# Will this change to a Trainium2 kernel pass its check?

The kernel runs 3 model parts in a row (ast, sdxl, stablelm) on the 8 cores of one Trainium2 chip. It is written with Tile and Bass and kept as a source tree under src/, which a build step joins into one file. The check builds it, runs it in the instruction-level simulator with the race detector on, and compares the outputs with a reference. The source before the change passes.

## The change

~~~diff
--- a/src/common/attend.py
+++ b/src/common/attend.py
@@ -8,14 +8,21 @@
     def after_unit(u):
         ex.drain("k", "q", "v")
         k.act.wait(nc.gpsimd, k.act.at)
-        ex.send("mix", mix_plan(heads, u, p.mixT, p.mix_in))
+        last = u == len(heads.units) - 1
+        ex.send("mix", mix_plan(heads, u, p.mixT, p.mix_in), ends=(lambda d: f"mixl{d}") if last else None)
     ready_qk = [p.got["k"], p.got["q"], (k.pool, p.ones), (k.act, k.act.at)]
     ex.sent("mix").wait(nc.scalar, ex.sent("mix").at)
     if before:
         before()
     k.warm(3 if before else 10, k.arena.banks[7])
     att.run(ready_qk, [p.got["v"]], after_unit)
-    p.got["mix"] = ex.got("mix", 8 * heads.slots)
+    p.got["mix"] = ex.got("mix", 8 * (heads.slots - 1))
+    marks = {d: ex.got(f"mixl{d}", 1) for d in range(8)}
+    for eng, ds in ((nc.scalar, (0, 1, 2, 3)), (nc.vector, (4, 5)), (nc.gpsimd, (6, 7))):
+        for d in ds:
+            marks[d][0].wait(eng, marks[d][1])
+    for d in range(8):
+        marks[d][0].wait(nc.tensor, marks[d][1])
     if after:
         after()
     else:
~~~

## Review

The diff alone shows the mix sends of the last unit moved to eight semaphores named mixl0 to mixl7. How does src/common/attend.py build the sends and the waits around this change?

~~~text
$ cat -n src/common/attend.py | sed -n '1,60p'
1	from src.common.dims import ACTF, ALU, AXIS, BF16, HEAD, P, SCALE, UNIT
2	from src.common.heads import mix_plan
3	V_COLS = HEAD + 2
4	def attend(k, p, heads, window, before=None, after=None):
5	    ex, nc = k.exchange, k.nc
6	    att = Attention(k, heads, p)
7	    k.stream.window(window, p.got["v"])
8	    def after_unit(u):
9	        ex.drain("k", "q", "v")
10	        k.act.wait(nc.gpsimd, k.act.at)
11	        ex.send("mix", mix_plan(heads, u, p.mixT, p.mix_in))
12	    ready_qk = [p.got["k"], p.got["q"], (k.pool, p.ones), (k.act, k.act.at)]
13	    ex.sent("mix").wait(nc.scalar, ex.sent("mix").at)
14	    if before:
15	        before()
16	    k.warm(3 if before else 10, k.arena.banks[7])
17	    att.run(ready_qk, [p.got["v"]], after_unit)
18	    p.got["mix"] = ex.got("mix", 8 * heads.slots)
19	    if after:
20	        after()
21	    else:
22	        nc.scalar.preload_act_table(ACTF.Gelu_apprx_tanh)
23	    k.warm(4 if after else 8, k.arena.banks[5])
24	class Attention:
25	    def __init__(self, k, heads, p):
26	        self.k, self.h = k, heads
27	        self.Q, self.K, self.V, self.mixT, self.PT, self.mixn = p.Q, p.K, p.V, p.mixT, p.PT, p.mixn
28	        b = k.arena.banks
29	        self.s_banks, self.t_banks, self.a_bank, self.r_bank = b[0:2], [b[2:4], b[4:6]], b[6], b[7]
30	        self.nm2, self.nmb, self.recs = p.maxima
31	        self.row_marks, self.t_marks, self.norm_marks = {}, {}, {}
32	    def run(self, ready_qk, ready_v, after_unit):
33	        nc = self.k.nc
34	        self.ready_v, self.after_unit = ready_v, after_unit
35	        for tally, mark in ready_qk:
36	            tally.wait(nc.tensor, mark)
37	        last = len(self.h.units) - 1
38	        steps = [(u, tb, half) for u in range(last + 1) for tb in range(3) for half in range(2)]
39	        def scores(n, warm=0):
40	            for s in steps[:n]:
41	                self.score(*s)
42	                self.k.warm(warm, self.a_bank, P)
43	            del steps[:n]
44	        scores(6, warm=1)
45	        self.row(0)
46	        scores(2)
47	        lag = None
48	        for u in range(last + 1):
49	            for j in range(3):
50	                self.probs(u, j)
51	                scores(1 if (u, j) > (0, 0) else 2)
52	                if lag is not None:
53	                    self.values(*lag)
54	                lag = (u, j)
55	                if j == 1 and u < last:
56	                    self.row(u + 1)
57	                if j == 2 and u > 0:
58	                    self.turn(u - 1)
59	                scores(1)
60	        self.values(*lag)
~~~

The lines showed that attend sends mix per unit and stores in p.got["mix"] what ex.got returns for 8 * heads.slots, with its reader not yet shown. Where are ex.send, sent, got and drain defined and used across src/?

~~~text
$ grep -rnE '\.send\(|\.sent\(|\.got\(|\.drain\(|got\[|ends=|class |mix_plan|\.units|\.slots' src
src/sdxl/self_attention.py:20:    k.stream.window(13, p.got["pair_a"])
src/sdxl/self_attention.py:22:    for tally, mark in [*p.h_ready, p.got["pair_a"]]:
src/sdxl/self_attention.py:32:    tally, mark = p.got["mix"]
src/sdxl/self_attention.py:35:    ex.sent("y0").wait(nc.vector, ex.sent("y0").at)
src/sdxl/layer.py:22:    k.exchange.send("y1", lambda me, to: [(p.y1[:, :], y1_all[me * OWN : (me + 1) * OWN, :])] if to == 0 else [])
src/sdxl/layer.py:23:    k.exchange.got("y1", CORES)
src/sdxl/mlp.py:63:    k.exchange.send("sums", lambda me, to: moves, distances=(slot,), ends=lambda d: f"sums{d}")
src/sdxl/mlp.py:66:    got = {slot: ex.got(f"sums{slot}", 1) for slot in (3, 2, 1)}
src/sdxl/mlp.py:73:            tally, mark = got[slot]
src/sdxl/plan.py:23:class Plan:
src/sdxl/memory.py:65:    k.exchange.send("memory", lambda me, to: key_moves(p, me) + value_moves(p, me))
src/sdxl/memory.py:66:    p.got["memory"] = k.exchange.got("memory", 8)
src/sdxl/memory.py:82:    tally, mark = p.got["memory"]
src/sdxl/cross_attention.py:15:    memory.send(k, p)
src/sdxl/cross_attention.py:111:    tally, mark = p.got["memory"]
src/sdxl/cross_attention.py:116:    k.exchange.sent("mix").wait(nc.vector, k.exchange.sent("mix").at)
src/schedule.py:60:        k.exchange.drain()
src/common/norm.py:2:class NormBuffers:
src/common/arena.py:87:class Arena:
src/common/core.py:7:class Core:
src/common/stream.py:7:class Entry:
src/common/stream.py:14:class HalfEntry(Entry):
src/common/stream.py:19:class Side:
src/common/stream.py:22:class Stream:
src/common/mlp.py:3:class Norm:
src/common/mlp.py:7:class Mlp:
src/common/mlp.py:16:    out, sent = buffer[:, 0], ex.sent(c.groups[-1][1])
src/common/mlp.py:25:        ex.drain(*c.lands_on)
src/common/mlp.py:29:    ex.send(c.groups[-1][1], to_slot, distances=list(names), ends=lambda d: names[d])
src/common/mlp.py:31:        p.got[name] = ex.got(name, sum(1 for s in slots if s))
src/common/mlp.py:43:        tally, mark = p.got[got]
src/common/tally.py:1:class Tally:
src/common/tally.py:17:class Slot:
src/common/consts.py:12:class Columns:
src/common/exchange.py:6:class Exchange:
src/common/exchange.py:18:    def send(self, name, plan, distances=range(CORES), ends=None):
src/common/exchange.py:40:                self.nc.gpsimd.remote_dma_fused(transfers, local_sem=self.sent(name).sem)
src/common/exchange.py:48:                    self.nc.gpsimd.sem_inc(self.sent(name).sem, max(counts))
src/common/exchange.py:49:        self.sent(name).expect(counts.pop())
src/common/exchange.py:51:        self.send(name, lambda me, to: [(src, slot(me))], distances=(2, 4, 6, 1), ends=lambda d: f"{name}{d}")
(99 lines in all)
~~~

The grep pointed to src/common/exchange.py as the class with send, sent, got and drain. How does send choose the remote semaphore with ends, how are counts kept, and what does got return?

~~~text
$ cat -n src/common/exchange.py | sed -n '1,80p'
1	from concourse import bass
2	from src.common.chip import ARMS, ENGINES, FAR, NEAR, place_of, rank_of
3	from src.common.dims import CORES
4	from src.common.tally import Tally
5	PORTS = 32
6	class Exchange:
7	    def __init__(self, k):
8	        self.k, self.nc = k, k.nc
9	        self.arrivals, self.departures = {}, {}
10	    def arrived(self, name):
11	        if name not in self.arrivals:
12	            self.arrivals[name] = Tally(self.k.tc, f"arrived_{name}")
13	        return self.arrivals[name]
14	    def sent(self, name):
15	        if name not in self.departures:
16	            self.departures[name] = Tally(self.k.tc, f"sent_{name}")
17	        return self.departures[name]
18	    def send(self, name, plan, distances=range(CORES), ends=None):
19	        ends = ends or (lambda d: name)
20	        for d in distances:
21	            self.arrived(ends(d))
22	        counts, idle = set(), []
23	        for arm in self.nc.gpsimd.switch_core_id(n=ARMS):
24	            me = rank_of(arm)
25	            transfers = []
26	            for mask, group in ((NEAR, range(0, 4)), (FAR, range(4, 8))):
27	                pieces = []
28	                for d in distances:
29	                    if d not in group:
30	                        continue
31	                    moves = plan(me, me ^ d)
32	                    end = dict(write_sem=self.arrived(ends(d)).sem, **place_of(arm, me ^ d))
33	                    moves = [m for src, dst in moves for m in cut(src, dst)]
34	                    if mask == FAR:
35	                        moves = moves[len(moves) // 2 :] + moves[: len(moves) // 2]
36	                    pieces += [([src], [bass.Dst(dst, **end)]) for src, dst in moves]
37	                if pieces:
38	                    transfers.append(bass.RemoteDMATransfer(dma_engine_mask=mask, pieces=pieces))
39	            if transfers:
40	                self.nc.gpsimd.remote_dma_fused(transfers, local_sem=self.sent(name).sem)
41	                counts.add(ENGINES * len(transfers))
42	            else:
43	                idle.append(rank_of(arm))
44	        assert len(counts) == 1, (name, counts)
45	        if idle:
46	            for arm in self.nc.gpsimd.switch_core_id(n=ARMS):
47	                if rank_of(arm) in idle:
48	                    self.nc.gpsimd.sem_inc(self.sent(name).sem, max(counts))
49	        self.sent(name).expect(counts.pop())
50	    def spread(self, name, src, slot, eng):
51	        self.send(name, lambda me, to: [(src, slot(me))], distances=(2, 4, 6, 1), ends=lambda d: f"{name}{d}")
52	        copy, tally = (eng.tensor_copy, self.k.dve) if eng is self.nc.vector else (eng.copy, self.k.act)
53	        for arm in eng.switch_core_id(n=ARMS):
54	            copy(slot(rank_of(arm)), src).then_inc(tally.sem, 1)
55	        marks = [(tally, tally.expect(1)), self.got(f"{name}1", 1)]
56	        for d in (2, 4, 6):
57	            tally, mark = self.got(f"{name}{d}", 1)
58	            marks.append((tally, mark))
59	            tally.wait(self.nc.gpsimd, mark)
60	            self.send(f"{name}_on", lambda me, to, d=d: [(slot(me ^ d), slot(me ^ d))], distances=(1,))
61	        return marks + [self.got(f"{name}_on", 3)]
62	    def reached(self, eng, marks, halfway):
63	        tally, mark = marks[2]
64	        tally.wait(eng, mark)
65	        halfway()
66	        for tally, mark in marks:
67	            tally.wait(eng, mark)
68	    def got(self, name, senders):
69	        return self.arrived(name), self.arrived(name).expect(ENGINES * senders)
70	    def drain(self, *names):
71	        for name, tally in self.departures.items():
72	            if not names or name in names:
73	                tally.wait(self.nc.gpsimd, tally.at)
74	def cut(src, dst):
75	    side = dst if "SB" in str(dst.space) else src
76	    first, n = side.start_partition(), side.shape[0]
77	    edges = [0] + [e for e in range(1, n) if (first + e) % PORTS == 0] + [n]
78	    return [(src[a:z], dst[a:z]) for a, z in zip(edges, edges[1:])]
~~~

The lines showed that ends picks the arrival tally per distance and got expects ENGINES per sender. How does Tally in src/common/tally.py allocate semaphores, count and wait?

~~~text
$ cat -n src/common/tally.py | sed -n '1,60p'
1	class Tally:
2	    def __init__(self, tc, name):
3	        self.sem = tc.alloc_semaphore(name)
4	        self.at = 0
5	        self.seen = {}
6	    def tick(self, ins, by=1):
7	        ins.then_inc(self.sem, by)
8	        self.at += by
9	        return self.at
10	    def expect(self, by):
11	        self.at += by
12	        return self.at
13	    def wait(self, eng, mark):
14	        if mark > self.seen.get(eng.engine, 0):
15	            eng.wait_ge(self.sem, mark)
16	            self.seen[eng.engine] = mark
17	class Slot:
18	    def __init__(self, ap):
19	        self.ap = ap
20	        self.credits = []
21	    def claim(self, eng):
22	        for tally, mark in self.credits:
23	            tally.wait(eng, mark)
24	        self.credits = []
25	    def give(self, tally, mark=None):
26	        self.credits.append((tally, tally.at if mark is None else mark))
~~~

The lines showed that Tally.wait is an at-least wait and that self.seen skips repeats per engine. How does src/common/heads.py turn heads.units into pieces, and is every destination given moves in the last unit?

~~~text
$ cat -n src/common/heads.py | sed -n '1,80p'
1	from src.common.dims import CORES, HALF, HEAD, OWN, P, TOKENS, UNIT
2	class Heads:
3	    def __init__(self, full, runs):
4	        self.full, self.slots, self.runs = full, full + 1, runs
5	        self.halves = [[h for first, n in half for h in range(first, first + n)] for half in runs]
6	        for rank in range(CORES):
7	            assert {self.half(self.head(rank, s)) for s in range(self.slots)} == {0, 1}
8	        self.units = [(f, 2 * f * UNIT + h * UNIT, range(4 * h, 4 * h + 4)) for f in range(full) for h in (0, 1)]
9	        self.units.append((full, 2 * full * UNIT, range(CORES)))
10	    def head(self, rank, slot):
11	        return CORES * slot + rank if slot < self.full else CORES * slot + rank // 2
12	    def half(self, head):
13	        return 0 if head in self.halves[0] else 1
14	    def made_by(self, me, to):
15	        mine = self.halves[me % 2]
16	        return [(s, mine.index(self.head(to, s))) for s in range(self.slots) if self.head(to, s) in mine]
17	    def queries(self, rank, slot):
18	        return (0, OWN) if slot < self.full else (rank % 2 * HALF, HALF)
19	    def mix_col(self, slot):
20	        return TOKENS if slot == 2 else 0
21	    def mix_rows(self, slot):
22	        return slice(HEAD, P) if slot == 1 else slice(0, HEAD)
23	def rows_of(head):
24	    return slice(head % 2 * HEAD, head % 2 * HEAD + HEAD)
25	def token_runs(rank, first=0, count=OWN, at=None):
26	    start = OWN * rank + first if at is None else at
27	    out, done = [], 0
28	    while done < count:
29	        chunk, p = divmod(start + done, P)
30	        n = min(count - done, P - p)
31	        out.append((first + done, n, chunk, p))
32	        done += n
33	    return out
34	def k_plan(h, kT, K):
35	    def plan(me, to):
36	        out = []
37	        for s, i in h.made_by(me, to):
38	            for group, rank in enumerate((me, me ^ 1)):
39	                src = kT[rows_of(i), i // 2, group * OWN : (group + 1) * OWN]
40	                out.append((src, K[0:HEAD, s, OWN * rank : OWN * (rank + 1)]))
41	        return out
42	    return plan
43	def q_plan(h, qT, Q):
44	    def plan(me, to):
45	        out = []
46	        for s, i in h.made_by(me, to):
47	            first, n = h.queries(to, s)
48	            for group, rank in enumerate((me, me ^ 1)):
49	                at, col = group * OWN + first, 2 * s * UNIT + n * rank
50	                out.append((qT[rows_of(i), i // 2, at : at + n], Q[0:HEAD, col : col + n]))
51	        return out
52	    return plan
53	def v_plan(h, v, V):
54	    def plan(me, to):
55	        out = []
56	        for s, i in h.made_by(me, to):
57	            col = (HEAD + 2) * s
58	            for group, rank in enumerate((me, me ^ 1)):
59	                for row, n, chunk, p in token_runs(rank):
60	                    out.append((v[row : row + n, group, i * HEAD : (i + 1) * HEAD], V[p : p + n, chunk, col : col + HEAD]))
61	        return out
62	    return plan
63	def mix_plan(h, unit, mixT, mix_in):
64	    slot, _, ranks = h.units[unit]
65	    def plan(me, to):
66	        if to not in ranks:
67	            return []
68	        head, (first, n) = h.head(me, slot), h.queries(me, slot)
69	        at = h.mix_col(slot) + n * to
70	        return [(mixT[h.mix_rows(slot), at : at + n], mix_in[rows_of(head), head // 2, first : first + n])]
71	    return plan
~~~

The lines showed that units carry four ranks for full slots and all ranks in the last unit. That file holds the plan of moves, not who consumes the arrivals. What does src/sdxl/self_attention.py wait for, on which engine, and does that wait now name a lower mark of mix?

~~~text
$ cat -n src/sdxl/self_attention.py | sed -n '1,60p'
1	from src.common.dims import ALU
2	from src.common.mlp import Norm, share
3	from src.common.qkv import Split, kqv
4	from src.common.residual import project
5	from src.sdxl.config import CHUNKS, EPS, HEADS, PIECES, WIDTH
6	WRAP = 768
7	def qkv(k, p, y0, pieces):
8	    cols = p.cols
9	    norm = Norm(
10	        CHUNKS,
11	        EPS,
12	        lambda c: cols.get("g_a", c),
13	        lambda c: cols.get("b_a", c),
14	        on_act=3,
15	        groups=(((0, 1), "pair_a"),),
16	        targets=lambda b: [b, b + 6] if b < 4 else [b],
17	    )
18	    pieces = pieces + [(0, WIDTH - WRAP, *pieces[-1][2:])]
19	    share(k, p, norm, y0, pieces, lambda: k.warm(10, k.arena.banks[5]), buffer=p.h_pair, blocks=WRAP // 128)
20	    k.stream.window(13, p.got["pair_a"])
21	    k.warm(9, k.arena.banks[5])
22	    for tally, mark in [*p.h_ready, p.got["pair_a"]]:
23	        tally.wait(k.nc.tensor, mark)
24	    kqv(k, p, Split("sdxl", HEADS, CHUNKS, blocks=(2, 2, 1), pieces=((0, 320), (320, 320))))
25	def out(k, p, y0):
26	    nc, ex = k.nc, k.exchange
27	    bias = p.wide_of("b_o")
28	    k.loaded("sdxl_b_o", nc.vector)
29	    k.dve.wait(nc.vector, p.x_mark)
30	    k.dve.tick(nc.vector.tensor_tensor(p.xb[:, :WRAP], y0[:, :], bias[:, :WRAP], op=ALU.add))
31	    m = k.dve.tick(nc.vector.tensor_tensor(p.xb[:, WRAP:], y0[:, : WIDTH - WRAP], bias[:, WRAP:], op=ALU.add))
32	    tally, mark = p.got["mix"]
33	    k.stream.window(39, (tally, mark))
34	    tally.wait(nc.tensor, mark)
35	    ex.sent("y0").wait(nc.vector, ex.sent("y0").at)
36	    return project(k, p, "sdxl_o", p.mix_in, CHUNKS, PIECES, k.arena.banks[0:4], m)
~~~

The lines showed one move per sender and destination in the last unit, before exchange.py cuts it into pieces, out() waiting for got["mix"] on tensor and in stream.window(39). The list was cut and shows no line of src/ast or src/stablelm; which files other than sdxl and common call attend, window or use got["mix"]?

~~~text
$ grep -rnE 'attend\(|window\(|got\["mix|sent\("mix|"mix"|mix_in|mixT|mixl' src
src/sdxl/self_attention.py:20:    k.stream.window(13, p.got["pair_a"])
src/sdxl/self_attention.py:32:    tally, mark = p.got["mix"]
src/sdxl/self_attention.py:33:    k.stream.window(39, (tally, mark))
src/sdxl/self_attention.py:36:    return project(k, p, "sdxl_o", p.mix_in, CHUNKS, PIECES, k.arena.banks[0:4], m)
src/sdxl/layer.py:14:    attend(k, p, HEADS, window=66, after=lambda: memory.turn(k, p))
src/sdxl/mlp.py:15:        lands_on=("q", "k", "v", "mix", "memory"),
src/sdxl/mlp.py:33:    k.stream.window(9, (k.pe, k.pe.at))
src/sdxl/mlp.py:69:    k.stream.window(9, *got.values())
src/sdxl/plan.py:35:        self.Q, self.K, self.V, self.PT, self.mixn, self.mix_in = ast.Q, ast.K, ast.V, ast.PT, ast.mixn, ast.mix_in
src/sdxl/plan.py:37:        self.mixT = a.shared("mixT", [P, 3 * UNIT], BF16, tag="sdxl_mixT")
src/sdxl/cross_attention.py:105:    k.act.tick(nc.scalar.copy(p.mix_in[:, first : first + count, :], src))
src/sdxl/cross_attention.py:113:    k.stream.window(39, (tally, mark))
src/sdxl/cross_attention.py:116:    k.exchange.sent("mix").wait(nc.vector, k.exchange.sent("mix").at)
src/sdxl/cross_attention.py:145:    return project(k, p, "sdxl_co", p.mix_in, CHUNKS, PIECES, k.arena.banks[0:4], xb_mark)
src/schedule.py:27:        k.stream.window(2)
src/schedule.py:29:        k.stream.window(10)
src/schedule.py:41:            k.stream.window(8, h_arrived)
src/common/arena.py:13:    mix_in=(25216, 1920),
src/common/arena.py:42:    mixT=(27904, 2304),
src/common/arena.py:80:    lm_mixT=(44480, 1280),
src/common/stream.py:45:    def window(self, kilobytes, *after):
src/common/mlp.py:46:            k.stream.window(c.windows[got], (tally, mark))
src/common/attend.py:4:def attend(k, p, heads, window, before=None, after=None):
src/common/attend.py:7:    k.stream.window(window, p.got["v"])
src/common/attend.py:11:        ex.send("mix", mix_plan(heads, u, p.mixT, p.mix_in))
src/common/attend.py:13:    ex.sent("mix").wait(nc.scalar, ex.sent("mix").at)
src/common/attend.py:18:    p.got["mix"] = ex.got("mix", 8 * heads.slots)
src/common/attend.py:27:        self.Q, self.K, self.V, self.mixT, self.PT, self.mixn = p.Q, p.K, p.V, p.mixT, p.PT, p.mixn
src/common/attend.py:155:        k.act.tick(nc.scalar.copy(self.mixT[rows, at : at + UNIT], out[:, :UNIT]))
src/common/heads.py:63:def mix_plan(h, unit, mixT, mix_in):
src/common/heads.py:70:        return [(mixT[h.mix_rows(slot), at : at + n], mix_in[rows_of(head), head // 2, first : first + n])]
src/ast/layer.py:19:        attend(k, p, HEADS, window=(22, 31)[i], before=constants if i == 1 else None)
src/ast/plan.py:41:        self.mixT = a.shared("mixT", [P, TOKENS], BF16, tag="ast_mixT")
src/ast/plan.py:42:        self.mix_in = a.kept("mix_in", [P, 10, OWN], BF16)
src/ast/attention.py:33:    tally, mark = p.got["mix"]
src/ast/attention.py:34:    k.stream.window(13, (tally, mark))
src/ast/attention.py:36:    return project(k, p, f"ast{i}_o", p.mix_in, CHUNKS, PIECES, k.arena.banks[0:2], m)
src/stablelm/output.py:7:    p.got["lm_mix", b] = k.exchange.spread(f"lm_mix{b}_", p.mixT[:, b, :], lambda r: p.mix_all[:, r, b, :], nc.scalar)
src/stablelm/inputs.py:19:    k.stream.window(40, *p.got["lm_h"])
src/stablelm/plan.py:42:        self.mixT = a.shared("lm_mixT", [P, 2, POSITIONS], BF16)
(41 lines in all)
~~~

out() hands the mix mark to stream.window; whether that mark guards memory is unread. How does src/common/stream.py use the window's mark, on which engine, and what does it allow to be written?

~~~text
$ cat -n src/common/stream.py | sed -n '1,80p'
1	from src.common.arena import RING
2	from src.common.chip import ARMS, rank_of
3	from src.common.dims import HEAD, P
4	from src.common.tally import Tally
5	STEP = 3200
6	AHEAD = 4
7	class Entry:
8	    def __init__(self, name, src, chunks, cols):
9	        self.name, self.src, self.chunks, self.cols = name, src, chunks, cols
10	        self.bytes = 2 * chunks * cols
11	        self.offset = self.ap = None
12	        self.marks = []
13	        self.freed = None
14	class HalfEntry(Entry):
15	    def __init__(self, name, w, chunks, heads):
16	        self.w, self.widths = w, [n * HEAD for _, n in heads.runs[0]]
17	        self.firsts = [[first * HEAD for first, _ in half] for half in heads.runs]
18	        super().__init__(name, None, chunks, sum(self.widths))
19	class Side:
20	    def __init__(self, name, emit, size):
21	        self.name, self.emit, self.bytes = name, emit, size
22	class Stream:
23	    def __init__(self, k):
24	        self.k, self.nc, self.eng = k, k.nc, k.nc.sync
25	        self.sems = [Tally(k.tc, f"load{i}") for i in range(2 * AHEAD)]
26	        self.queue, self.resident, self.by_name, self.late = [], [], {}, []
27	        self.head = 0
28	        self.steps = []
29	        self.ahead = 3
30	    def add(self, items):
31	        self.queue += items
32	        for e in items:
33	            assert e.name not in self.by_name, e.name
34	            self.by_name[e.name] = e
35	    def use(self, name, eng=None):
36	        e = self.by_name[name]
37	        while e.ap is None:
38	            self.late.append(self.queue[0].name)
39	            assert self._next(), f"{name}: the ring is too small for this order"
40	        for tally, mark in e.marks:
41	            tally.wait(eng or self.nc.tensor, mark)
42	        return e.ap
43	    def release(self, name, mark=None):
44	        self.by_name[name].freed = self.k.pe.at if mark is None else mark
45	    def window(self, kilobytes, *after):
46	        left = 1024 * kilobytes
47	        while self.queue and self.queue[0].bytes <= left:
48	            size = self.queue[0].bytes
49	            for tally, mark in after:
50	                tally.wait(self.eng, mark)
51	            if not self._next():
52	                return
53	            left -= size
54	    def _next(self):
55	        e = self.queue[0]
56	        if isinstance(e, Side):
57	            self.queue.pop(0)
58	            e.emit()
59	            return True
60	        at = self.head if self.head + e.bytes <= RING else 0
61	        over = [r for r in self.resident if r.offset < at + e.bytes and r.offset + r.bytes > at]
62	        if any(r.freed is None for r in over):
63	            return False
64	        self.queue.pop(0)
65	        for r in over:
66	            self.k.pe.wait(self.eng, r.freed)
67	        self.resident = [r for r in self.resident if r not in over] + [e]
68	        e.offset = at
69	        flat = self.k.arena.ring[:, at // 2 : at // 2 + e.bytes // 2]
70	        e.ap = flat.rearrange("p (c m) -> p c m", c=e.chunks)
71	        step = max(1, STEP // (2 * e.cols))
72	        for c in range(0, e.chunks, step):
73	            part = slice(c, min(c + step, e.chunks))
74	            if isinstance(e, HalfEntry):
75	                self._step(lambda rank: self._half(e, part, rank % 2), by_rank=True, loads=2)
76	            else:
77	                self._step(lambda rank: [(e.ap[:, part], e.src[:, part])])
78	        e.marks = self.steps[-AHEAD:]
79	        self.head = at + e.bytes
80	        return True
~~~

The lines showed that window waits act on sync alone. attend's tail of Attention was not yet shown. In src/common/attend.py, when is after_unit called for the last unit?

~~~text
$ cat -n src/common/attend.py | sed -n '60,139p'
60	        self.values(*lag)
61	        self.turn(last)
62	    def score(self, u, tb, half):
63	        k, nc = self.k, self.k.nc
64	        slot, q0, _ = self.h.units[u]
65	        bank = self.s_banks[half]
66	        bank.claim(nc.tensor)
67	        q = self.Q[:, q0 + tb * P : q0 + (tb + 1) * P]
68	        m = k.pe.tick(nc.tensor.matmul(bank.ap[:, :UNIT], lhsT=q, rhs=self.K[:, slot, half * UNIT : (half + 1) * UNIT], start=True, stop=True))
69	        k.pe.wait(nc.vector, m)
70	        k.dve.tick(nc.vector.tensor_reduce(self.nm2[:, u % 2, tb, half : half + 1], bank.ap[:, :UNIT], axis=AXIS.X, op=ALU.max, negate=True))
71	        bank.give(k.dve)
72	        if (tb, half) == (2, 1):
73	            k.dve.wait(nc.vector, k.dve.at)
74	            if u >= 2:
75	                k.pe.wait(nc.vector, self.row_marks[u - 2][0])
76	            nm = self.nm2[:, u % 2]
77	            k.dve.tick(nc.vector.tensor_tensor(self.nmb[:, u % 2, 0:3], nm[:, :, 0], nm[:, :, 1], op=ALU.min))
78	            self.row_marks[u] = [None, k.dve.at]
79	    def row(self, u):
80	        k, nc = self.k, self.k.nc
81	        _, q0, _ = self.h.units[u]
82	        k.dve.wait(nc.tensor, self.row_marks[u][1])
83	        self.r_bank.claim(nc.tensor)
84	        out = self.r_bank.ap[HEAD : HEAD + 1]
85	        for tb in range(3):
86	            ins = nc.tensor.matmul(out[:, tb * P : (tb + 1) * P], lhsT=self.nmb[:, u % 2, tb : tb + 1], rhs=k.ident[:], start=True, stop=True)
87	        m = self.row_marks[u][0] = k.pe.tick(ins)
88	        k.pe.wait(nc.scalar, m)
89	        self.row_marks[u][1] = k.act.tick(nc.scalar.copy(self.Q[HEAD : HEAD + 1, q0 : q0 + UNIT], out[:, :UNIT]))
90	        self.r_bank.give(k.act)
91	    def probs(self, u, j):
92	        k, nc = self.k, self.k.nc
93	        slot, q0, _ = self.h.units[u]
94	        if j == 0:
95	            k.act.wait(nc.tensor, self.row_marks[u][1])
96	        pair = self.t_banks[(3 * u + j) % 2]
97	        for i, bank in enumerate(pair):
98	            bank.claim(nc.tensor)
99	            keys = self.K[:, slot, (2 * j + i) * P : (2 * j + i + 1) * P]
100	            ins = nc.tensor.matmul(bank.ap[:, :UNIT], lhsT=keys, rhs=self.Q[:, q0 : q0 + UNIT], start=True, stop=True)
101	        k.pe.wait(nc.scalar, k.pe.tick(ins))
102	        first = 2 + 2 * ((3 * u + j) % 2)
103	        src = k.arena.psum[:, first : first + 2, :UNIT]
104	        pt = self.PT[u % 2]
105	        if j == 0:
106	            pt.claim(nc.scalar)
107	        self.t_marks[u, j] = k.act.tick(nc.scalar.activation(pt.ap[:, 2 * j : 2 * j + 2, :], src, ACTF.Exp, scale=SCALE))
108	        for bank in pair:
109	            bank.give(k.act)
110	    def values(self, u, j):
111	        k, nc = self.k, self.k.nc
112	        slot, _, _ = self.h.units[u]
113	        if (u, j) == (0, 0):
114	            for tally, mark in self.ready_v:
115	                tally.wait(nc.tensor, mark)
116	        if j == 0:
117	            self.a_bank.claim(nc.tensor)
118	        k.act.wait(nc.tensor, self.t_marks[u, j])
119	        pt, n = self.PT[u % 2], HEAD + 1
120	        for c in (2 * j, 2 * j + 1):
121	            v = self.V[:, c, V_COLS * slot : V_COLS * slot + n]
122	            for tb in range(3):
123	                ins = nc.tensor.matmul(
124	                    self.a_bank.ap[:, tb * n : (tb + 1) * n],
125	                    lhsT=pt.ap[:, c, tb * P : (tb + 1) * P],
126	                    rhs=v,
127	                    start=(c, tb) == (0, 0),
128	                    stop=c == 5,
129	                    skip_group_check=True,
130	                )
131	        if j < 2:
132	            return
133	        k.pe.wait(nc.vector, k.pe.tick(ins))
134	        pt.give(k.pe)
135	        sums = self.a_bank.ap[:, : 3 * n].rearrange("t (b n) -> t b n", b=3)
136	        rec = self.recs[:, u % 2, 0:3]
137	        k.dve.wait(nc.vector, k.dve.tick(nc.vector.reciprocal(rec, sums[:, :, HEAD])))
138	        mixn = self.mixn[u % 2]
139	        mixn.claim(nc.vector)
~~~

src/ast/layer.py was named by the grep as a second caller. Does it run attend in a loop there, and what follows each round?

~~~text
$ cat -n src/ast/layer.py | sed -n '1,50p'
1	from src.ast.attention import out, qkv
2	from src.ast.config import HEADS, LAYERS, WIDTH
3	from src.ast.mlp import mlp
4	from src.common.attend import attend
5	from src.common.consts import clear_qk, zero_row
6	from src.common.dims import CORES, OWN
7	def run(k, p, warm, constants, sdxl):
8	    nc = k.nc
9	    clear_qk(k, p.Q, p.K, p.V)
10	    loaded = k.loaded("x", nc.vector)
11	    pieces = [(0, 384, *loaded), (384, WIDTH, *loaded)]
12	    p.x_mark = k.dve.tick(nc.vector.tensor_copy(p.x[:, :WIDTH], p.x_in[:]))
13	    k.warm(14, k.arena.banks[5])
14	    p.cols.turn(k.arena.banks[0])
15	    for i in range(LAYERS):
16	        x = p.x_in if i == 0 else p.x
17	        qkv(k, p, i, x, pieces, warm)
18	        p.ones = zero_row(k, p.Q)
19	        attend(k, p, HEADS, window=(22, 31)[i], before=constants if i == 1 else None)
20	        if i == 1:
21	            sdxl.load_wide(k, ("b_o",))
22	        pieces = out(k, p, i)
23	        pieces = mlp(k, p, i, pieces, i == LAYERS - 1, warm)
24	    return pieces
25	def gather(k, p, y0_all):
26	    k.dve.wait(k.nc.gpsimd, p.x_mark)
27	    k.exchange.send("y0", lambda me, to: [(p.y0[:, :], y0_all[me * OWN : (me + 1) * OWN, :])] if to == 0 else [])
28	    k.exchange.got("y0", CORES)
~~~

src/ast/attention.py line 33 reads got["mix"] and passes it to a window at line 34. Which engines wait there, and what do they touch afterwards?

~~~text
$ cat -n src/ast/attention.py | sed -n '1,50p'
1	from src.ast.config import CHUNKS, EPS, HEADS, PIECES, WIDTH
2	from src.common.dims import ALU
3	from src.common.mlp import Norm, share
4	from src.common.qkv import Split, kqv
5	from src.common.residual import project
6	def qkv(k, p, i, x, pieces, filler):
7	    cols = p.cols
8	    norm = Norm(CHUNKS, EPS, lambda c: cols.get(("g_a", i), c), lambda c: cols.get(("b_a", i), c), on_act=2, groups=(((0, 1), "pair_a"),))
9	    share(k, p, norm, x, pieces, filler)
10	    if i == 0:
11	        p.more_loads(p.got["pair_a"])
12	    k.warm(9, k.arena.banks[5])
13	    for tally, mark in [*p.h_ready, p.got["pair_a"]]:
14	        tally.wait(k.nc.tensor, mark)
15	    def bias(name, first, n):
16	        at = cols.first[(f"b_{name}", "run 0", i)] + first if first < 2 else cols.first[(f"b_{name}", "run 1")] + i
17	        return cols.cols[:, at : at + n]
18	    split = Split(
19	        f"ast{i}",
20	        HEADS,
21	        CHUNKS,
22	        blocks=(2, 1),
23	        pieces=((0, WIDTH // 2),),
24	        bias=bias,
25	        v_bias=lambda at, n: (k.loaded(f"b_v{i}", k.nc.vector), p.wide_of("b_v", i)[:, at : at + n])[1],
26	    )
27	    kqv(k, p, split)
28	def out(k, p, i):
29	    nc = k.nc
30	    k.dve.wait(nc.vector, p.x_mark)
31	    k.loaded(f"b_o{i}", nc.vector)
32	    m = k.dve.tick(nc.vector.tensor_tensor(p.xb[:, :WIDTH], p.x[:, :WIDTH], p.wide_of("b_o", i), op=ALU.add))
33	    tally, mark = p.got["mix"]
34	    k.stream.window(13, (tally, mark))
35	    tally.wait(nc.tensor, mark)
36	    return project(k, p, f"ast{i}_o", p.mix_in, CHUNKS, PIECES, k.arena.banks[0:2], m)
~~~

In attend.py, lines 140 on hold the turn that fills mixT. Which engine finishes the last unit there, and is after_unit called after it?

~~~text
$ cat -n src/common/attend.py | sed -n '138,165p'
138	        mixn = self.mixn[u % 2]
139	        mixn.claim(nc.vector)
140	        k.dve.tick(nc.vector.tensor_tensor(mixn.ap, sums[:, :, :HEAD], rec.unsqueeze(2).to_broadcast([P, 3, HEAD]), op=ALU.mult))
141	        self.a_bank.give(k.dve)
142	        self.norm_marks[u] = k.dve.at
143	    def turn(self, u):
144	        k, nc = self.k, self.k.nc
145	        slot, q0, _ = self.h.units[u]
146	        rows = self.h.mix_rows(slot)
147	        k.dve.wait(nc.tensor, self.norm_marks[u])
148	        self.r_bank.claim(nc.tensor)
149	        out, mixn = self.r_bank.ap.bitcast(BF16)[rows], self.mixn[u % 2]
150	        for tb in range(3):
151	            ins = nc.tensor.transpose(out[:, tb * P : (tb + 1) * P], mixn.ap[:, tb, :], k.ident[:])
152	        k.pe.wait(nc.scalar, k.pe.tick(ins))
153	        mixn.give(k.pe)
154	        at = self.h.mix_col(slot) + (q0 - 2 * slot * UNIT)
155	        k.act.tick(nc.scalar.copy(self.mixT[rows, at : at + UNIT], out[:, :UNIT]))
156	        self.r_bank.give(k.act)
157	        self.after_unit(u)
~~~

The lines showed that turn(last) calls after_unit last of all, and that attend runs in a loop in ast and once in sdxl. By how much each write semaphore rises was not shown; src/common/exchange.py line 51 already names several per send. The pool size and code ordering later mixl increments stay open. Does the changed kernel pass?

## Verdict

1. The last unit's mix sends now raise mixl0 to mixl7 at the receiver instead of mix; scalar, vector and gpsimd wait for subsets, tensor for all eight.
2. Counts: src/common/heads.py lines 8 and 9 give each receiver 8 senders per full slot, so 8 * (slots - 1) matches mix; the last unit covers range(CORES), one sender per distance, matching got(..., 1).
3. Reads of mix_in: formerly the full mix mark guarded tensor (self_attention.py line 34 of sdxl, attention.py line 35 of ast). Now tensor waits for mix there and for all eight marks before that.
4. Sync's window mark is weaker. stream.py line 66 still waits for pe before ring reuse.
5. Deadlock: attend.py line 61 issues the last send before the new waits; gpsimd before it waits for departures and act, not for this call's mixl marks. These lines close the deadlock question as far as the order of the last send and the new waits goes.
6. Reused mixl counts across attend calls weigh most: a later increment needs q and k from every core (heads.py line 7), sent by gpsimd after its own waits. That kqv's copies order scalar and vector too is likely but unread, so open.
7. Also open: the semaphore pool's size and the per-destination rise; exchange.py line 51 and sdxl/mlp.py line 63 use distinct ends already. Both are likely harmless.

Forecast: passes.

## The check

~~~text
tile_stack_ast_sdxl_stablelm.py: 38 modules, 2202 lines
Relative error of output 0 in the simulator: 3.789e-03
Relative error of output 1 in the simulator: 4.636e-03
Relative error of output 2 in the simulator: 4.814e-03
1 passed
~~~

## What the pass rests on

The run passed with relative errors 3.789e-03, 4.636e-03 and 4.814e-03, which does not show why. The waits of tensor on mixl are the likely guard of mix_in. Which engine reads mix_in in project in src/common/residual.py, and which waits stand ahead of that read?

~~~text
$ cat -n src/common/residual.py | sed -n '1,50p'
1	from src.common.dims import ALU, OWN
2	from src.common.proj import tokens_major
3	def project(k, p, layer, lhs, chunks, pieces, banks, xb_mark, first=0):
4	    nc, out = k.nc, []
5	    for n, ((entry, col, at, cols), bank) in enumerate(zip(pieces, banks)):
6	        w = k.stream.use(f"{layer}{entry}")
7	        bank.claim(nc.tensor)
8	        m = k.pe.tick(tokens_major(k, bank.ap[:OWN, :cols], lhs, w, chunks, col, cols))
9	        if n + 1 == len(pieces) or pieces[n + 1][0] != entry:
10	            k.stream.release(f"{layer}{entry}", m)
11	        k.pe.wait(nc.vector, m)
12	        out.append(add(k, p.x, p.xb, bank, at, cols, xb_mark))
13	    p.x_mark = k.dve.at
14	    return out
15	def add(k, x, xb, bank, at, cols, xb_mark):
16	    k.dve.wait(k.nc.vector, xb_mark)
17	    part = slice(at, at + cols)
18	    m = k.dve.tick(k.nc.vector.tensor_tensor(x[:, part], bank.ap[:OWN, :cols], xb[:, part], op=ALU.add))
19	    bank.give(k.dve)
20	    return (at, at + cols, k.dve, m)
~~~

The read of mix_in is by tensor at residual.py line 8, behind stream.use on the weights and the bank claim, with the xb mark on vector. In src/ast/plan.py, where in the weights does ast0_o stand?

~~~text
$ cat -n src/ast/plan.py | sed -n '1,29p'
1	from src.ast.config import CHUNKS, HEADS, LAYERS, OWN_BLOCKS, WIDTH
2	from src.common.arena import KEPT, KEPT_PLAN, SHARED, SHARED_PLAN
3	from src.common.consts import Columns
4	from src.common.dims import BF16, F32, HEAD, OWN, P, TOKENS, UNIT
5	from src.common.stream import Entry, HalfEntry, Side, rows
6	from src.common.tally import Slot
7	COLUMN_KEYS = ("g_a", "b_a", "g_m", "b_m", "b_up")
8	HALF_KEYS = ("b_k", "b_q")
9	WIDE_KEYS = ("b_v", "b_o", "b_down")
10	def columns(k):
11	    parts = [(key, k.ins[f"ast_{key}"].rearrange("l n -> (l n)")) for key in COLUMN_KEYS]
12	    for key in HALF_KEYS:
13	        w = k.ins[f"ast_{key}"]
14	        spans = [[slice(first * HEAD, (first + n) * HEAD) for first, n in half] for half in HEADS.runs]
15	        for i in range(LAYERS):
16	            parts.append(((key, "run 0", i), [w[i, half[0]].rearrange("(b p) -> b p", p=P) for half in spans]))
17	        parts.append(((key, "run 1"), [w[:, half[1]] for half in spans]))
18	    return Columns(k, "ast", KEPT + KEPT_PLAN["cols"][0], parts, SHARED + SHARED_PLAN["scratch"][0])
19	def weights(k):
20	    out = []
21	    for i in range(LAYERS):
22	        out += [HalfEntry(f"ast{i}_{key}", k.ins[f"ast_w_{key}"][i], CHUNKS, HEADS) for key in ("k", "q", "v")]
23	        out.append(Entry(f"ast{i}_o", rows(k.ins["ast_w_o"][i], 0, CHUNKS), CHUNKS, WIDTH))
24	        up, down = k.ins["ast_w_up"][i], k.ins["ast_w_down"][i]
25	        out += [Entry(f"ast{i}_up{j}", rows(up, 0, CHUNKS, WIDTH * j, WIDTH), CHUNKS, WIDTH) for j in range(2)]
26	        out += [Entry(f"ast{i}_down{j}", rows(down, CHUNKS * j, CHUNKS), CHUNKS, WIDTH) for j in range(2)]
27	    return out
28	class Plan:
29	    def __init__(self, k):
~~~

The weights' arrival is one possible delay; the other question is whether any earlier write fills mix_in before the first ast read. Where do lines in src/ clear or memset tiles?

~~~text
$ grep -rnE 'memset|clear_qk|def tokens_major|lhsT=lhs|\.window\(' src
src/sdxl/self_attention.py:20:    k.stream.window(13, p.got["pair_a"])
src/sdxl/self_attention.py:33:    k.stream.window(39, (tally, mark))
src/sdxl/mlp.py:33:    k.stream.window(9, (k.pe, k.pe.at))
src/sdxl/mlp.py:46:                ins = nc.tensor.matmul(bank.ap[:, :cols], lhsT=lhsT, rhs=w[:, m % 5, at : at + cols], start=m == 0, stop=m == OWN_BLOCKS - 1)
src/sdxl/mlp.py:69:    k.stream.window(9, *got.values())
src/sdxl/memory.py:8:    pool(lambda: nc.gpsimd.memset(p.Vc[:, :, HEAD], 1.0))
src/sdxl/memory.py:9:    pool(lambda: nc.gpsimd.memset(p.nmcT[:], 0.0))
src/sdxl/memory.py:16:        k.pool.tick(nc.gpsimd.memset(p.q2[rows, :, side, :], 0.0))
src/sdxl/cross_attention.py:113:    k.stream.window(39, (tally, mark))
src/schedule.py:27:        k.stream.window(2)
src/schedule.py:29:        k.stream.window(10)
src/schedule.py:41:            k.stream.window(8, h_arrived)
src/common/proj.py:6:def tokens_major(k, out, hT, w, chunks, col, cols, first=0, start=True, stop=True):
src/common/norm.py:12:        k.pool.tick(k.nc.gpsimd.memset(self.small[:, 7:8], -0.5))
src/common/core.py:21:        self.dve.tick(self.nc.vector.memset(self.idle[:], 0.0))
src/common/mlp.py:46:            k.stream.window(c.windows[got], (tally, mark))
src/common/consts.py:4:    m = k.pool.tick(nc.gpsimd.memset(ident[:], 1.0))
src/common/consts.py:51:def clear_qk(k, Q, K, V):
src/common/consts.py:53:    k.dve.tick(nc.vector.memset(Q[64:P], 0.0))
src/common/consts.py:54:    k.dve.tick(nc.vector.memset(K[64:P], 0.0))
src/common/consts.py:55:    k.dve.tick(nc.vector.memset(V[:, :, 64::66], 1.0))
src/common/consts.py:62:    return k.pool.tick(nc.gpsimd.memset(Q[64:65], 0.0))
src/common/attend.py:7:    k.stream.window(window, p.got["v"])
src/ast/layer.py:5:from src.common.consts import clear_qk, zero_row
src/ast/layer.py:9:    clear_qk(k, p.Q, p.K, p.V)
src/ast/mlp.py:27:        ins = k.nc.tensor.matmul(bank.ap[:OWN, :cols], lhsT=lhsT, rhs=w[:, m % CHUNKS, at : at + cols], start=m == 0, stop=stop and m == OWN_BLOCKS - 1)
src/ast/attention.py:34:    k.stream.window(13, (tally, mark))
src/stablelm/output.py:24:                ins = nc.tensor.matmul(bank.ap[:n, :OWN_COLS], lhsT=lhsT, rhs=w[:, 2 * r + b, :], start=first_last[0], stop=first_last[1])
src/stablelm/layer.py:11:    pool(lambda: nc.gpsimd.memset(p.Q[:], 0.0))
src/stablelm/layer.py:12:    pool(lambda: nc.gpsimd.memset(p.K[:], 0.0))
src/stablelm/layer.py:13:    pool(lambda: nc.gpsimd.memset(p.K[HEAD : HEAD + 1], 1.0))
src/stablelm/layer.py:19:    nc_pool(k)(lambda: nc.gpsimd.memset(p.V[:, :, :, HEAD], 1.0))
src/stablelm/inputs.py:19:    k.stream.window(40, *p.got["lm_h"])
src/stablelm/plan.py:79:            m = k.dve.tick(nc.vector.memset(p.anglesT[:], 1.0))
src/stablelm/plan.py:90:    pool(lambda: nc.gpsimd.memset(p.masks[:], 0.0))
src/stablelm/weights.py:13:                ins = nc.tensor.matmul(bank.ap[:, 2 * n + b : 2 * n + b + 1], lhsT=lhsT, rhs=p.shift[:, c : c + 1], start=c == 0, stop=c == CHUNKS - 1)
src/stablelm/heads.py:15:        ins = nc.tensor.matmul(out, lhsT=lhsT, rhs=rhs, start=c == 0, stop=c == XN_CHUNKS - 1)
~~~

The lines showed no memset of mix_in, and ast0_o follows k, q and v in the weights, so the attend window, which waits for v, likely loads it before the mix. Without tensor's waits for the eight marks, how does the run end?

Safety rests on tensor's waits for mixl0 to mixl7 in src/common/attend.py. They guard the read of mix_in by the matmuls of project in src/common/residual.py line 8 against the last unit's remote writes. The mix mark in out covers the earlier units, and the waits of scalar, vector and gpsimd hold those engines; residual.py line 16 has vector wait for the xb mark. Without the loop, tensor goes from the warm matmuls to project in the first ast layer and likely reads columns of mix_in that nothing has yet written.

~~~diff
--- a/src/common/attend.py
+++ b/src/common/attend.py
@@ -21,8 +21,6 @@
     for eng, ds in ((nc.scalar, (0, 1, 2, 3)), (nc.vector, (4, 5)), (nc.gpsimd, (6, 7))):
         for d in ds:
             marks[d][0].wait(eng, marks[d][1])
-    for d in range(8):
-        marks[d][0].wait(nc.tensor, marks[d][1])
     if after:
         after()
     else:
~~~

Likely a bad read: the build should succeed, then the simulator should stop in the first ast layer with an uninitialized read of mix_in by tensor's matmul in tokens_major, before a RaceCondition is named.

~~~text
tile_stack_ast_sdxl_stablelm.py: 38 modules, 2200 lines
E   concourse.bass_interp.WorkerRaceCondition: Worker process crashed during simulation: 1 (exit code 1), 2 (exit code 1), 4 (exit code 1)
E   Worker 1 raised bass_rust.RaceCondition: Multi-core race on timed_kernel/mix_in_113: prior op issued by core 0, current op issued by core 0 (detected on core 0)
E   READ(timed_kernel/mix_in_113) without proper synchronization with prior op WRITE(timed_kernel/mix_in_113) that updates arrived_mixl0 to 8, but this READ only waited on arrived_mixl0 >= 0.
E   Prior Instruction I-6552 :  PL RemoteDMAHostgenTriggerAnt out=[dt.bfloat16@timed_kernel/mix_in_113_set+384:[[960, 32], [1, 48]], dt.bfloat16@timed_kernel/mix_in_113_set+31104:[[960, 32], [1, 48]], dt.bfloat16@timed_kernel/mix_in_113_set+384:[[960, 32], [1, 48]], dt.bfloat16@timed_kernel/mix_in_113_set+31104:[[960, 32], [1, 48]], dt.bfloat16@timed_kernel/mix_in_113_set+384:[[960, 32], [1, 48]], dt.bfloat16@timed_kernel/mix_in_113_set+31104:[[960, 32], [1, 48]], dt.bfloat16@timed_kernel/mix_in_113_set+384:[[960, 32], [1, 48]], dt.bfloat16@timed_kernel/mix_in_113_set+31104:[[960, 32], [1, 48]], dt.bfloat16@timed_kernel/mix_in_113_set+31104:[[960, 32], [1, 48]], dt.bfloat16@timed_kernel/mix_in_113_set+384:[[960, 32], [1, 48]], dt.bfloat16@timed_kernel/mix_in_113_set+31104:[[960, 32], [1, 48]], dt.bfloat16@timed_kernel/mix_in_113_set+384:[[960, 32], [1, 48]], dt.bfloat16@timed_kernel/mix_in_113_set+31104:[[960, 32], [1, 48]], dt.bfloat16@timed_kernel/mix_in_113_set+384:[[960, 32], [1, 48]], dt.bfloat16@timed_kernel/mix_in_113_set+31104:[[960, 32], [1, 48]], dt.bfloat16@timed_kernel/mi
E   Current Instruction I-6834 :  PE Matmult out=[dt.float32@psum_set:[[4096, 96], [1, 384]]] in=[dt.bfloat16@timed_kernel/ring_94_set+9984:[[46592, 128], [1, 384]], dt.bfloat16@timed_kernel/mix_in_113_set+384:[[960, 128], [1, 96]]] start_tensor_calc=False stop_tensor_calc=False tile_size=(128, 128) tile_position=(0, 0)  layer=timed_kernel
E   Prior WRITE AP: PhysicalAccessPattern(ap=[[960, 32], [1, 48]], offset=31104, dtype=dt.bfloat16, dynamic_ap_info=None, memref='timed_kernel/mix_in_113', memsetref='timed_kernel/mix_in_113_set', shape_register=None, bass_ap=None)
E   Current READ AP: PhysicalAccessPattern(ap=[[960, 128], [1, 96]], offset=384, dtype=dt.bfloat16, dynamic_ap_info=None, memref='timed_kernel/mix_in_113', memsetref='timed_kernel/mix_in_113_set', shape_register=None, bass_ap=None)
E   Shadow view of prior WRITE:589
E   Shadow view of current READ:628
E   Prior Instruction Traceback:
E     File "test_sim_stack_ast_sdxl_stablelm.py", line 1161, in test_tile_stack_ast_sdxl_stablelm
E       _rtest()
E     File "test_sim_stack_ast_sdxl_stablelm.py", line 867, in test_tile_stack_ast_sdxl_stablelm
E       _ret = tile_stack_ast_sdxl_stablelm_kernel(tc, ins, outs)
E     File "src/main.py:26, in tile_stack_ast_sdxl_stablelm_kernel
E       schedule__run(tc, ins, outs)
E     File "src/schedule.py:46, in schedule__run
E       pieces = ast_layer__run(k, a, warm, constants, s)
E     File "src/ast/layer.py:19, in ast_layer__run
E       common_attend__attend(k, p, ast_config__HEADS, window=(22, 31)[i], before=constants if i == 1 else None)
E     File "src/common/attend.py:18, in common_attend__attend
E       att.run(ready_qk, [p.got["v"]], after_unit)
E     File "src/common/attend.py:66, in run
E       self.turn(last)
E     File "src/common/attend.py:162, in turn
E       self.after_unit(u)
E     File "src/common/attend.py:12, in after_unit
E       ex.send("mix", common_heads__mix_plan(heads, u, p.mixT, p.mix_in), ends=(lambda d: f"mixl{d}") if last else None)
E     File "src/common/exchange.py:40, in send
E       self.nc.gpsimd.remote_dma_fused(transfers, local_sem=self.sent(name).sem)
E     File "concourse/bass.py", line 778, in checked
E   Current Instruction Traceback:
E     File "test_sim_stack_ast_sdxl_stablelm.py", line 1161, in test_tile_stack_ast_sdxl_stablelm
E       _rtest()
E     File "test_sim_stack_ast_sdxl_stablelm.py", line 867, in test_tile_stack_ast_sdxl_stablelm
E       _ret = tile_stack_ast_sdxl_stablelm_kernel(tc, ins, outs)
E     File "src/main.py:26, in tile_stack_ast_sdxl_stablelm_kernel
E       schedule__run(tc, ins, outs)
E     File "src/schedule.py:46, in schedule__run
...
E     File "src/common/proj.py:8, in common_proj__tokens_major
E       ins = k.nc.tensor.matmul(
E   caused by RuntimeError: in instruction I-6834: OpDebugInfo(OpDebugInfoData { op_name: None, tensorizer_id: None, filename: Some("tile_stack_ast_sdxl_stablelm.py"), lineno: Some(839), bass_funcname: Some("common_proj__tokens_major"), kernel_name: Some("test_tile_stack_ast_sdxl_stablelm:timed_kernel"), 
E   (The other workers' errors are in this exception's `raised`, and on stderr.)
1 failed
~~~

## Why

In src/common/attend.py the last unit's sends into mix_in raise mixl0 to mixl7 at the receivers instead of mix, and tensor waits for all eight before project's matmuls in src/common/residual.py read mix_in. With tensor's eight waits removed the run failed: worker 1 names a RaceCondition between tensor's matmul and the remote write that updates arrived_mixl0, although scalar still waited for mixl0. That run does not isolate mixl1 to mixl7, the other engines' waits or the lower mix count.

The verdict held; the try's prediction slipped in expecting an uninitialized read, whereas worker 1's printed error is a RaceCondition.

In these runs, project's read of mix_in after attend held where tensor waited for all the last unit's arrivals, on mix or on mixl0 to mixl7, and failed where its mixl waits were removed.

Read before the verdict: src/common/attend.py:1-60, src/common/exchange.py:1-80, src/common/tally.py:1-60, src/common/heads.py:1-80, src/sdxl/self_attention.py:1-60, src/common/stream.py:1-80, src/common/attend.py:60-139, src/ast/layer.py:1-50, src/ast/attention.py:1-50, src/common/attend.py:138-165.
